# Will this change to a Trainium2 kernel pass its check?

The kernel runs 4 model parts in a row (deberta, vae, musicgen, opt350) on the 8 cores of one Trainium2 chip. It is written with Tile and Bass and kept as a source tree under src/, which a build step joins into one file. The check builds it, runs it in the instruction-level simulator with the race detector on, and compares the outputs with a reference. The source before the change passes.

## The change

~~~diff
--- a/src/deberta/attention.py
+++ b/src/deberta/attention.py
@@ -15,7 +15,7 @@
         self.wide, self.narrow = [env.banks("sa"), env.banks("sa")], env.banks("sb")
         self.early, self.late, self.acc = env.banks("t", BF), env.banks("t", BF), env.banks("o")
         self.c = {n: Counter(env.tc, f"att_{n}") for n in ("wide", "narrow", "half", "min", "exp", "early", "late", "copied", "lcopied", "product", "div", "inv", "store")}
-        self.tiles = [kt, v, *self.s, *self.p, *self.pt, *self.m, *self.low, self.inv, *self.wide, self.narrow, self.early, self.late, self.acc, *others]
+        self.tiles = [kt, v, *self.s, *self.p, *self.pt, *self.m, *self.low, self.inv, *self.wide, self.narrow, self.early, self.late, self.acc, env.consts.wide, *others]
     def scores_wide(self, u):
         c, pe, ps = self.c, self.env.nc.tensor, self.wide[u.i % 2]
         c["half"].wait(pe, u.i - 1)
@@ -87,6 +87,11 @@
         c["inv"].mark(dve.reciprocal(self.inv[:, :n], acc[:, :, E]))
         c["inv"].wait(dve, batch.number + 1)
         c["div"].mark(dve.tensor_tensor(out=self.m[batch.number % 2][:, :n, :], in0=acc[:, :, 0:E], in1=self.inv[:, :n].unsqueeze(2).to_broadcast([128, n, E]), op=ALU.mult))
+    def warm(self, n):
+        c, pe, wide = self.c, self.env.nc.tensor, self.env.consts.wide
+        c["min"].wait(pe, self.units)
+        for _ in range(n):
+            pe.matmul(self.wide[0][:, :512], lhsT=wide[:, :128], rhs=wide[:], start=True, stop=True)
     def store(self, batch):
         c, act = self.c, self.env.nc.scalar
         c["early"].wait(act, c["early"].n)
@@ -121,6 +126,8 @@
                     self.scores_narrow(ahead)
                 if behind:
                     self.copy_late(behind)
+                    if not now:
+                        self.warm(2)
                     self.product(behind)
                 if ended:
                     self.store(ended)
@@ -130,6 +137,8 @@
                 if behind and behind.slot == len(behind.batch.units) - 1:
                     ended = behind.batch
                     self.divide(ended, behind.i)
+                if i == len(flat) + 1:
+                    self.warm(4)
             early = [(self.c["store"], batches[main - 1].stored, [batches[0].send])]
             keys.update(done(self.c.values(), self.tiles + [batches[-1].send], early))
 class Batch:
--- a/src/deberta/layer.py
+++ b/src/deberta/layer.py
@@ -14,12 +14,14 @@
         inp, self.x, self.w = self.inputs, {}, {}
         inp.identify("act", "vector")
         self.bv, self.heads = inp.value_bias(), inp.head_vectors()
-        for name, i, n in (("", 2, 1), ("v", 3, 1), ("", 4, 2), ("k", 6, 2), ("q", 8, 2), ("", 0, 2)):
+        for name, i, n in (("", 2, 1), ("v", 3, 1), ("", 4, 2), ("k", 6, 2), ("q", 8, 2)):
             self.x |= inp.x_tiles(i, n)
             if name:
                 self.w[name] = inp.head_columns(name)
         inp.identify("sync")
-        self.tables = {n: inp.table(n) for n in "abr"}
+        self.tables = {"a": inp.table("a")}
+        self.x |= inp.x_tiles(0, 2)
+        self.tables |= {n: inp.table(n) for n in "br"}
     def load_rest(self):
         inp = self.inputs
         self.own_main, self.own_rest = inp.own_rows()
@@ -51,11 +53,12 @@
             else:
                 v.add(i - 1)
         k.add(768, 512)
+        inp.negate(self.tables["a"])
         for i in (0, 1):
             transpose_tile(env, xt, i, self.x[i])
             v.add(9 if i == 0 else 0)
+        self.q.rest()
         k.add(0, 256)
-        inp.negate(self.tables["a"])
         self.q.second()
         v.add(1)
         self.kt, self.v = k.t, v.v
@@ -63,7 +66,6 @@
             inp.negate(self.tables[n])
     def attend(self):
         env = self.env
-        self.q.rest()
         send, send_rest = env.arena("d_send"), env.arena("d_send_rest")
         self.mix_main, self.mix_rest = env.arena("d_mix"), env.arena("d_mix_rest")
         x = Exchange(env, [self.mix_main[:], self.mix_rest[:]], sems=2)
--- a/src/deberta/plan.py
+++ b/src/deberta/plan.py
@@ -10,7 +10,7 @@
     Buf("d_vec1", (128,), BF, "d_in", "d_in"),
     Buf("d_vec1T", (2,), F32, "d_in", "d_in"),
     Buf("d_bv", (128,), BF, "d_in", "d_in"),
-    Buf("d_qtmp", (512,), F32, "d_in", "d_att"),
+    Buf("d_qtmp", (512,), F32, "d_in", "d_in", 2),
     Buf("d_neg", (1,), F32, "d_in", "d_att"),
     Buf("d_pick", (2,), F32, "d_in", "d_att"),
     Buf("d_kT", (T,), BF, "d_in", "d_att"),
--- a/src/deberta/project.py
+++ b/src/deberta/project.py
@@ -25,7 +25,7 @@
     def __init__(self, env, w, bias, xt):
         nc = env.nc
         self.env, self.w, self.xt = env, w, xt
-        self.a, self.b, self.t = env.arena("d_qa"), env.arena("d_qb"), env.arena("d_qtmp")
+        self.a, self.b = env.arena("d_qa"), env.arena("d_qb")
         nc.gpsimd.memset(self.a[E:128, :], 0.0)
         nc.gpsimd.memset(self.b[0:E, :], 0.0)
         self.neg, self.pick = env.arena("d_neg"), env.arena("d_pick")
@@ -35,7 +35,7 @@
         out = self.a[0:E, lo : lo + n].rearrange("p (a b) -> p a b", b=128)
         self.env.nc.scalar.activation(out=out, in_=backwards(ps[0:E, :n]), func=ACT.Identity, bias=self.neg[0:E, :], scale=-SCALE)
     def _even(self, ps):
-        t = self.t[E:128, : ps.shape[1]].rearrange("p (a b) -> p a b", b=128)
+        t = self.env.arena("d_qtmp")[E:128, : ps.shape[1]].rearrange("p (a b) -> p a b", b=128)
         self.env.nc.vector.tensor_scalar(out=t, in0=backwards(ps), scalar1=self.pick[E:128, 0:1], scalar2=self.neg[E:128, :], op0=ALU.mult, op1=ALU.add)
         return t
     def _odd(self, ps, t, at):
~~~

## Review

The diff adds warm to src/deberta/attention.py, which waits on the min counter up to self.units and then writes self.wide[0] by matmul. This look starts from those hunks: how are the wide banks written, read and counted in lines 1 to 80, and where is self.units set?

~~~text
$ cat -n src/deberta/attention.py | sed -n '1,80p'
1	from src.common.consts import EVEN, ODD
2	from src.common.counters import Counter, done
3	from src.common.env import ACT, ALU, BF
4	from src.deberta.config import E, MAIN0, RT, T
5	SPLIT = 4
6	class Unit:
7	    def __init__(self, head, q, bias):
8	        self.head, self.q, self.bias = head, q, bias
9	class Attention:
10	    def __init__(self, env, kt, v, others):
11	        self.env, self.kt, self.v = env, kt, v
12	        new = lambda n: [env.arena(n), env.arena(n)]
13	        self.s, self.p, self.pt, self.m = new("d_s"), new("d_p"), new("d_pT"), new("d_mixn")
14	        self.low, self.inv = new("d_low"), env.arena("d_inv")
15	        self.wide, self.narrow = [env.banks("sa"), env.banks("sa")], env.banks("sb")
16	        self.early, self.late, self.acc = env.banks("t", BF), env.banks("t", BF), env.banks("o")
17	        self.c = {n: Counter(env.tc, f"att_{n}") for n in ("wide", "narrow", "half", "min", "exp", "early", "late", "copied", "lcopied", "product", "div", "inv", "store")}
18	        self.tiles = [kt, v, *self.s, *self.p, *self.pt, *self.m, *self.low, self.inv, *self.wide, self.narrow, self.early, self.late, self.acc, *others]
19	    def scores_wide(self, u):
20	        c, pe, ps = self.c, self.env.nc.tensor, self.wide[u.i % 2]
21	        c["half"].wait(pe, u.i - 1)
22	        for at in (0, 512):
23	            last = pe.matmul(ps[:, at : at + 512], lhsT=u.q, rhs=self.kt[:, at : at + 512], start=True, stop=True)
24	        c["wide"].mark(last)
25	    def scores_narrow(self, u):
26	        c, pe = self.c, self.env.nc.tensor
27	        c["min"].wait(pe, u.i)
28	        c["narrow"].mark(pe.matmul(self.narrow[:, :256], lhsT=u.q, rhs=self.kt[:, 1024:1280], start=True, stop=True))
29	    def minimum(self, u):
30	        c, dve, s, low = self.c, self.env.nc.vector, self.s[u.i % 2], self.low[u.i % 2]
31	        args = dict(scale=1.0, op0=ALU.add, op1=ALU.min)
32	        c["exp"].wait(dve, u.i - 1)
33	        c["wide"].wait(dve, u.i + 1)
34	        first = dve.tensor_tensor_reduce(out=s[:, :1024], in0=self.wide[u.i % 2][:], in1=u.bias[:, :1024], scalar=3.0e38, accum_out=low[:, 0:1], **args)
35	        c["half"].mark(first)
36	        c["narrow"].wait(dve, u.i + 1)
37	        c["half"].wait(dve, u.i + 1)
38	        last = dve.tensor_tensor_reduce(out=s[:, 1024:], in0=self.narrow[:, :256], in1=u.bias[:, 1024:], scalar=low[:, 0:1], accum_out=low[:, 1:2], **args)
39	        c["min"].mark(last)
40	    def weights(self, u):
41	        c, act = self.c, self.env.nc.scalar
42	        c["late"].wait(act, u.i - 1)
43	        c["min"].wait(act, u.i + 1)
44	        c["exp"].mark(act.activation(out=self.p[u.i % 2][:], in_=self.s[u.i % 2][:], func=ACT.Exp, bias=self.low[u.i % 2][:, 1:2], scale=-1.0))
45	    def turn_early(self, u, ended):
46	        c, pe, ident, n = self.c, self.env.nc.tensor, self.env.consts.ident, u.i if u else self.units
47	        c["copied"].wait(pe, n)
48	        c["store"].wait(pe, c["store"].n)
49	        if u:
50	            c["exp"].wait(pe, u.i + 1)
51	            for r in range(SPLIT):
52	                last = pe.transpose(self.early[:, 128 * r : 128 * (r + 1)], self.p[u.i % 2][:, 128 * r : 128 * (r + 1)], ident[:])
53	        if ended:
54	            c["div"].wait(pe, ended.number + 1)
55	            for i, v in enumerate(ended.units):
56	                at = 128 * (SPLIT + i)
57	                last = pe.transpose(self.early[E * v.head : E * (v.head + 1), at : at + 128], self.m[ended.number % 2][:, i, :], ident[:])
58	        c["early"].mark(last)
59	    def turn_late(self, u):
60	        c, pe = self.c, self.env.nc.tensor
61	        c["lcopied"].wait(pe, u.i)
62	        for r in range(SPLIT, RT):
63	            last = pe.transpose(self.late[:, 128 * (r - SPLIT) : 128 * (r - SPLIT + 1)], self.p[u.i % 2][:, 128 * r : 128 * (r + 1)], self.env.consts.ident[:])
64	        c["late"].mark(last)
65	    def copy_early(self, u):
66	        c, dve = self.c, self.env.nc.vector
67	        c["early"].wait(dve, u.i + 1)
68	        c["product"].wait(dve, u.i - 1)
69	        c["copied"].mark(dve.tensor_copy(out=self.pt[u.i % 2][:, : 128 * SPLIT], in_=self.early[:, : 128 * SPLIT]))
70	    def copy_late(self, u):
71	        c, act = self.c, self.env.nc.scalar
72	        c["late"].wait(act, u.i + 1)
73	        c["product"].wait(act, u.i - 1)
74	        c["lcopied"].mark(act.copy(out=self.pt[u.i % 2][:, 128 * SPLIT :], in_=self.late[:, : 128 * (RT - SPLIT)]))
75	    def product(self, u):
76	        c, pe = self.c, self.env.nc.tensor
77	        c["div"].wait(pe, u.batch.number)
78	        c["copied"].wait(pe, u.i + 1)
79	        c["lcopied"].wait(pe, u.i + 1)
80	        for r in range(RT):
~~~

Lines 19 to 39 write self.wide in scores_wide after the half count and read it in minimum before half and min; self.units is used in line 46 but not set in these lines. Following the diff hunks at warm and the loop: where do warm, product, store and done stand in the loop, and where is units set?

~~~text
$ cat -n src/deberta/attention.py | sed -n '75,150p'
75	    def product(self, u):
76	        c, pe = self.c, self.env.nc.tensor
77	        c["div"].wait(pe, u.batch.number)
78	        c["copied"].wait(pe, u.i + 1)
79	        c["lcopied"].wait(pe, u.i + 1)
80	        for r in range(RT):
81	            last = pe.matmul(self.acc[:, 65 * u.slot : 65 * u.slot + 65], lhsT=self.pt[u.i % 2][:, 128 * r : 128 * (r + 1)], rhs=self.v[:, r, u.head, :], start=r == 0, stop=r == RT - 1)
82	        c["product"].mark(last)
83	    def divide(self, batch, last_unit):
84	        c, dve, n = self.c, self.env.nc.vector, len(batch.units)
85	        c["product"].wait(dve, last_unit + 1)
86	        acc = self.acc[:, : 65 * n].rearrange("p (u c) -> p u c", c=65)
87	        c["inv"].mark(dve.reciprocal(self.inv[:, :n], acc[:, :, E]))
88	        c["inv"].wait(dve, batch.number + 1)
89	        c["div"].mark(dve.tensor_tensor(out=self.m[batch.number % 2][:, :n, :], in0=acc[:, :, 0:E], in1=self.inv[:, :n].unsqueeze(2).to_broadcast([128, n, E]), op=ALU.mult))
90	    def store(self, batch):
91	        c, act = self.c, self.env.nc.scalar
92	        c["early"].wait(act, c["early"].n)
93	        c["copied"].wait(act, c["copied"].n)
94	        for inst in batch.store(self.early[:, 128 * SPLIT :]):
95	            c["store"].mark(inst)
96	        batch.stored = c["store"].n
97	    def run(self, batches, main):
98	        flat, ended = [], None
99	        for number, b in enumerate(batches):
100	            b.number = number
101	            for slot, u in enumerate(b.units):
102	                u.i, u.slot, u.batch = len(flat), slot, b
103	                flat.append(u)
104	        self.units = len(flat)
105	        get = lambda i: flat[i] if 0 <= i < len(flat) else None
106	        keys = {}
107	        with self.env.tc.tile_critical(name="attention", done=keys):
108	            for i in range(-2, len(flat) + 2):
109	                ahead, following, now, behind = get(i + 2), get(i + 1), get(i), get(i - 1)
110	                if now:
111	                    self.weights(now)
112	                if following:
113	                    self.minimum(following)
114	                if ahead:
115	                    self.scores_wide(ahead)
116	                if now or ended:
117	                    self.turn_early(now, ended)
118	                if now:
119	                    self.copy_early(now)
120	                if ahead:
121	                    self.scores_narrow(ahead)
122	                if behind:
123	                    self.copy_late(behind)
124	                    self.product(behind)
125	                if ended:
126	                    self.store(ended)
127	                    ended = None
128	                if now:
129	                    self.turn_late(now)
130	                if behind and behind.slot == len(behind.batch.units) - 1:
131	                    ended = behind.batch
132	                    self.divide(ended, behind.i)
133	            early = [(self.c["store"], batches[main - 1].stored, [batches[0].send])]
134	            keys.update(done(self.c.values(), self.tiles + [batches[-1].send], early))
135	class Batch:
136	    def __init__(self, units, store, send):
137	        self.units, self.store, self.send = units, store, send
138	def forwards(x):
139	    return x.rearrange("p (a b) -> p a b", b=128)[:, :, ::-1]
140	def batches(env, q, tables, send, send_rest):
141	    ta, tb, tr = (tables[n] for n in "abr")
142	    act, col = env.nc.scalar, env.consts.col
143	    def store_a(first):
144	        return lambda ps: [act.copy(out=send[0:E, first : first + 4, :], in_=forwards(ps[0:E, :]))]
145	    def halves(out, src):
146	        return [act.activation(out=out(4 * h), in_=src, func=ACT.Copy, scale=col(mask, E, 128)) for h, mask in ((0, EVEN), (1, ODD))]
147	    def rest_rows(lo, hi, first, n):
148	        return send_rest[lo:hi, first : first + n, :].rearrange("p s t -> p (s t)").rearrange("p (a b) -> p a b", b=128)
149	    def store_b(ps):
150	        return halves(lambda first: send[E:128, first : first + 4, :], forwards(ps[E:128, :]))
~~~

The first lines showed the banks sa, sb, t and o and the counts, while line 46 used self.units. This look follows d_qtmp, the consts.wide name and the release list from the diff: which lines in src name them, and who uses d_qtmp?

~~~text
$ grep -rnE 'd_qtmp|consts\.wide|\.wide\b|def done|def arena|def banks|d_vec1|d_neg|\.rest\(|\.second\(|def negate|def table|def x_tiles' src
src/deberta/layer.py:59:        self.q.second()
src/deberta/layer.py:66:        self.q.rest()
src/deberta/inputs.py:14:    def x_tiles(self, i, n=1):
src/deberta/inputs.py:30:        c = Columns(self.env, "d_vec1", 2)
src/deberta/inputs.py:42:    def table(self, name):
src/deberta/inputs.py:51:    def negate(self, t):
src/deberta/project.py:28:        self.a, self.b, self.t = env.arena("d_qa"), env.arena("d_qb"), env.arena("d_qtmp")
src/deberta/project.py:31:        self.neg, self.pick = env.arena("d_neg"), env.arena("d_pick")
src/deberta/plan.py:10:    Buf("d_vec1", (128,), BF, "d_in", "d_in"),
src/deberta/plan.py:11:    Buf("d_vec1T", (2,), F32, "d_in", "d_in"),
src/deberta/plan.py:13:    Buf("d_qtmp", (512,), F32, "d_in", "d_att"),
src/deberta/plan.py:14:    Buf("d_neg", (1,), F32, "d_in", "d_att"),
src/deberta/attention.py:15:        self.wide, self.narrow = [env.banks("sa"), env.banks("sa")], env.banks("sb")
src/deberta/attention.py:18:        self.tiles = [kt, v, *self.s, *self.p, *self.pt, *self.m, *self.low, self.inv, *self.wide, self.narrow, self.early, self.late, self.acc, *others]
src/deberta/attention.py:20:        c, pe, ps = self.c, self.env.nc.tensor, self.wide[u.i % 2]
src/deberta/attention.py:34:        first = dve.tensor_tensor_reduce(out=s[:, :1024], in0=self.wide[u.i % 2][:], in1=u.bias[:, :1024], scalar=3.0e38, accum_out=low[:, 0:1], **args)
src/schedule.py:73:    v.second(rest.step)
src/common/counters.py:12:def done(counters, tiles, early=()):
src/common/consts.py:27:        self.wide = new("c_wide")
src/common/consts.py:28:        nc.vector.memset(self.wide[:], 0.0)
src/common/consts.py:47:            env.nc.tensor.matmul(ps[:, :512], lhsT=self.wide[:, :128], rhs=self.wide[:], start=True, stop=True)
~~~

Line 104 sets units to len(flat); line 133 onwards follows the last warm, which marks no counter; consts.py line 28 writes consts.wide and line 47 reads it. Hazards: warm's uncounted writes and c_wide reads after release, d_qtmp slots and bytes, moved loads. From d_qtmp and rest in the grep: how do the lines of project.py hold t?

~~~text
$ cat -n src/deberta/project.py | sed -n '1,80p'
1	from src.common.consts import EVEN, ODD
2	from src.common.env import ACT, ALU, BF, F32
3	from src.deberta.config import D, E, KD, MAIN0, RT, SCALE, T
4	def transpose_tile(env, xt, i, x):
5	    nc = env.nc
6	    ps = env.banks("t", BF, D)
7	    for k in range(KD):
8	        nc.tensor.transpose(ps[:, 128 * k : 128 * (k + 1)], x[:, 128 * k : 128 * (k + 1)], env.consts.ident[:])
9	    nc.vector.tensor_copy(out=xt[:, :, 128 * i : 128 * (i + 1)], in_=ps[:].rearrange("p (k t) -> p k t", k=KD))
10	def _project(env, w, xt, lo, n):
11	    ps = env.banks("m")
12	    for k in range(KD):
13	        env.nc.tensor.matmul(ps[:, :n], lhsT=w[:, k, 0:128], rhs=xt[:, k, lo : lo + n], start=k == 0, stop=k == KD - 1)
14	    return ps
15	def backwards(x):
16	    return x.rearrange("p (a b) -> p a b", b=128)[:, :, ::-1]
17	class Keys:
18	    def __init__(self, env, w, bias, xt):
19	        self.env, self.w, self.bias, self.xt = env, w, bias, xt
20	        self.t = env.arena("d_kT")
21	    def add(self, lo, n):
22	        ps = _project(self.env, self.w, self.xt, lo, n)
23	        self.env.nc.scalar.activation(out=self.t[:, lo : lo + n], in_=ps[:, :n], func=ACT.Identity, bias=self.bias, scale=1.0)
24	class Queries:
25	    def __init__(self, env, w, bias, xt):
26	        nc = env.nc
27	        self.env, self.w, self.xt = env, w, xt
28	        self.a, self.b, self.t = env.arena("d_qa"), env.arena("d_qb"), env.arena("d_qtmp")
29	        nc.gpsimd.memset(self.a[E:128, :], 0.0)
30	        nc.gpsimd.memset(self.b[0:E, :], 0.0)
31	        self.neg, self.pick = env.arena("d_neg"), env.arena("d_pick")
32	        nc.vector.tensor_scalar_mul(self.neg[:], bias, -SCALE)
33	        nc.vector.tensor_scalar_mul(self.pick[:], env.consts.rank[:, EVEN : ODD + 1], -SCALE)
34	    def _head_a(self, ps, lo, n):
35	        out = self.a[0:E, lo : lo + n].rearrange("p (a b) -> p a b", b=128)
36	        self.env.nc.scalar.activation(out=out, in_=backwards(ps[0:E, :n]), func=ACT.Identity, bias=self.neg[0:E, :], scale=-SCALE)
37	    def _even(self, ps):
38	        t = self.t[E:128, : ps.shape[1]].rearrange("p (a b) -> p a b", b=128)
39	        self.env.nc.vector.tensor_scalar(out=t, in0=backwards(ps), scalar1=self.pick[E:128, 0:1], scalar2=self.neg[E:128, :], op0=ALU.mult, op1=ALU.add)
40	        return t
41	    def _odd(self, ps, t, at):
42	        out = self.b[E:128, at : at + ps.shape[1]].rearrange("p (a b) -> p a b", b=128)
43	        self.env.nc.vector.scalar_tensor_tensor(out=out, in0=backwards(ps), scalar=self.pick[E:128, 1:2], in1=t, op0=ALU.mult, op1=ALU.add)
44	    def first(self):
45	        ps = _project(self.env, self.w, self.xt, MAIN0, 512)
46	        self._head_a(ps, MAIN0, 512)
47	        self.kept = self._even(ps[E:128, :])
48	    def second(self):
49	        ps = _project(self.env, self.w, self.xt, MAIN0 + 512, 512)
50	        self._head_a(ps, MAIN0 + 512, 512)
51	        self._odd(ps[E:128, :], self.kept, 0)
52	    def rest(self):
53	        ps = _project(self.env, self.w, self.xt, 0, 256)
54	        self._head_a(ps, 0, 256)
55	        self._odd(ps[E:128, 128:256], self._even(ps[E:128, 0:128]), 512)
56	class Values:
57	    def __init__(self, env, w, bias, xt):
58	        self.env, self.w, self.bias, self.xt = env, w, bias, xt
59	        self.v = env.arena("d_v")
60	        env.nc.vector.memset(self.v[:, :, :, E : E + 1], 1.0)
61	    def add(self, i):
62	        ps = self.env.banks("m")
63	        for k in range(KD):
64	            self.env.nc.tensor.matmul(ps[:, :128], lhsT=self.xt[:, k, 128 * i : 128 * (i + 1)], rhs=self.w[:, k, 0:128], start=k == 0, stop=k == KD - 1)
65	        pair = lambda x: x.rearrange("p (h e) -> p h e", h=2)
66	        self.env.nc.vector.tensor_add(out=self.v[:, i, :, 0:E], in0=pair(ps[:, :128]), in1=pair(self.bias[:]))
~~~

The grep showed rest at layer.py line 66 and second at line 59, and d_qtmp in plan.py line 13. This look follows the layer.py hunks: in which order do the loads, projections, negates and attention stand, and which tiles are passed on to Attention?

~~~text
$ cat -n src/deberta/layer.py | sed -n '1,80p'
1	from src.common.env import ACT
2	from src.common.exchange import Collect, Exchange
3	from src.deberta.attention import Attention, batches
4	from src.deberta.config import KD, MAIN0, OWN_MAIN, OWN_REST, T
5	from src.deberta.inputs import Inputs
6	from src.deberta.mlp import Main
7	from src.deberta.project import Keys, Queries, Values, transpose_tile
8	from src.deberta.rest import Rest
9	class Layer:
10	    def __init__(self, env):
11	        self.env = env
12	        self.inputs = Inputs(env)
13	    def load_first(self):
14	        inp, self.x, self.w = self.inputs, {}, {}
15	        inp.identify("act", "vector")
16	        self.bv, self.heads = inp.value_bias(), inp.head_vectors()
17	        for name, i, n in (("", 2, 1), ("v", 3, 1), ("", 4, 2), ("k", 6, 2), ("q", 8, 2), ("", 0, 2)):
18	            self.x |= inp.x_tiles(i, n)
19	            if name:
20	                self.w[name] = inp.head_columns(name)
21	        inp.identify("sync")
22	        self.tables = {n: inp.table(n) for n in "abr"}
23	    def load_rest(self):
24	        inp = self.inputs
25	        self.own_main, self.own_rest = inp.own_rows()
26	        self.mlp_w = {"wo": inp.output_weight()}
27	        self.cols, self.vectors = inp.vectors()
28	        self.mlp_w["up"], self.mlp_w["down"] = inp.mlp_weights()
29	    def project(self):
30	        env, inp = self.env, self.inputs
31	        xt = env.arena("d_xT")
32	        for i in (2, 3):
33	            transpose_tile(env, xt, i, self.x[i])
34	        inp.arrange(self.w["v"])
35	        v = Values(env, self.w["v"], self.bv, xt)
36	        v.add(2)
37	        for i in (4, 5):
38	            transpose_tile(env, xt, i, self.x[i])
39	            v.add(i - 1)
40	        self.heads.turn()
41	        inp.arrange(self.w["k"])
42	        k = Keys(env, self.w["k"], self.heads["k"], xt)
43	        self.q = Queries(env, self.w["q"], self.heads["q"], xt)
44	        k.add(256, 512)
45	        v.add(5)
46	        for i in (6, 7, 8, 9):
47	            transpose_tile(env, xt, i, self.x[i])
48	            if i == 6:
49	                inp.arrange(self.w["q"])
50	                self.q.first()
51	            else:
52	                v.add(i - 1)
53	        k.add(768, 512)
54	        for i in (0, 1):
55	            transpose_tile(env, xt, i, self.x[i])
56	            v.add(9 if i == 0 else 0)
57	        k.add(0, 256)
58	        inp.negate(self.tables["a"])
59	        self.q.second()
60	        v.add(1)
61	        self.kt, self.v = k.t, v.v
62	        for n in "br":
63	            inp.negate(self.tables[n])
64	    def attend(self):
65	        env = self.env
66	        self.q.rest()
67	        send, send_rest = env.arena("d_send"), env.arena("d_send_rest")
68	        self.mix_main, self.mix_rest = env.arena("d_mix"), env.arena("d_mix_rest")
69	        x = Exchange(env, [self.mix_main[:], self.mix_rest[:]], sems=2)
70	        self.load_rest()
71	        att = Attention(env, self.kt, self.v, [self.q.a, self.q.b, *self.tables.values(), env.consts.ident, env.consts.rank])
72	        att.run(batches(env, self.q, self.tables, send, send_rest), 3)
73	        x.scatter(self.mix_main[:], send[:].rearrange("p s t -> p (s t)"), 0)
74	        x.scatter(self.mix_rest[:], send_rest[:].rearrange("p s t -> p (s t)"), 1)
75	        x.close()
76	        self.cols.turn()
77	        self.main = Main(env, self.mlp_w, self.cols, self.vectors)
78	        self.rest = Rest(env, self.mlp_w, self.cols)
79	        env.nc.scalar.preload_act_table(ACT.Gelu_apprx_tanh)
80	    def collect(self, rows):
~~~

The grep placed d_qtmp at plan.py line 13 with stages d_in to d_att, where the diff has d_in to d_in with a count of two. Which stages and sizes do the other buffers of plan.py have, and what else lies in d_att?

~~~text
$ cat -n src/deberta/plan.py | sed -n '1,60p'
1	from src.common.arena import Buf
2	from src.common.env import BF, F32
3	from src.deberta.config import D, KD, KF, OWN_MAIN, OWN_REST, RT, T
4	from src.deberta.inputs import WA, WB, WR
5	BUFFERS = [
6	    Buf("d_x", (2, D), BF, "d_in", "d_in", 6),
7	    Buf("d_xT", (KD, T), BF, "d_in", "d_att"),
8	    *(Buf(f"d_w{n}", (KD, 192), BF, "d_in", "d_in") for n in "kv"),
9	    Buf("d_wq", (KD, 192), BF, "d_in", "d_att"),
10	    Buf("d_vec1", (128,), BF, "d_in", "d_in"),
11	    Buf("d_vec1T", (2,), F32, "d_in", "d_in"),
12	    Buf("d_bv", (128,), BF, "d_in", "d_in"),
13	    Buf("d_qtmp", (512,), F32, "d_in", "d_att"),
14	    Buf("d_neg", (1,), F32, "d_in", "d_att"),
15	    Buf("d_pick", (2,), F32, "d_in", "d_att"),
16	    Buf("d_kT", (T,), BF, "d_in", "d_att"),
17	    Buf("d_qa", (T,), BF, "d_in", "d_att"),
18	    Buf("d_qb", (640,), BF, "d_in", "d_att"),
19	    Buf("d_v", (RT, 2, 65), BF, "d_in", "d_att"),
20	    *(Buf(f"d_bias_{n}", (w,), BF, "d_in", "d_att") for n, w in (("a", WA), ("b", WB), ("r", WR))),
21	    Buf("d_s", (T,), F32, "d_att", "d_att", 2),
22	    Buf("d_p", (T,), BF, "d_att", "d_att", 2),
23	    Buf("d_pT", (T,), BF, "d_att", "d_att", 2),
24	    Buf("d_low", (2,), F32, "d_att", "d_att", 2),
25	    Buf("d_inv", (4,), F32, "d_att", "d_att"),
26	    Buf("d_mixn", (4, 64), BF, "d_att", "d_att", 2),
27	    Buf("d_send", (8, OWN_MAIN), BF, "d_att", "d_att"),
28	    Buf("d_send_rest", (8, OWN_REST), BF, "d_att", "d_att"),
29	    Buf("d_mix", (8, OWN_MAIN), BF, "d_att", "d_mlp"),
30	    Buf("d_mix_rest", (8, OWN_REST), BF, "d_att", "d_mlp"),
31	    Buf("d_own", (D,), BF, "d_in", "d_mlp"),
32	    Buf("d_own_rest", (D,), BF, "d_in", "d_mlp"),
33	    Buf("d_wo", (8, D), BF, "d_in", "d_mlp"),
34	    Buf("d_up", (KD, KF * 128), BF, "d_in", "v2"),
35	    Buf("d_down", (KF, D), BF, "d_in", "v3"),
36	    Buf("d_vec2", (128,), BF, "d_in", "d_att"),
37	    Buf("d_vec2T", (60,), F32, "d_att", "v3"),
38	    Buf("d_rows", (2, D), BF, "d_in", "d_mlp"),
39	    Buf("dm_t", (D,), BF, "d_mlp", "v1"),
40	    Buf("dm_x1T", (KD, OWN_MAIN), BF, "d_mlp", "d_mlp"),
41	    Buf("dm_hid", (KF, OWN_MAIN), BF, "d_mlp", "d_mlp"),
42	    Buf("dm_y", (D,), BF, "v1", "v3"),
43	    *(Buf(f"dr_{n}", (KD, OWN_REST), t, "d_mlp", "v3") for n, t in (("z", F32), ("c", F32), ("w", BF), ("x1T", BF), ("yT", BF))),
44	    Buf("dr_hid", (KF, OWN_REST), BF, "v1", "v3"),
45	    Buf("dr_y", (D,), BF, "v2", "m1"),
46	]
~~~

The grep before placed done at counters.py line 12 without its body, and gave no definition of arena or banks. Over all of src, which lines define the arena, bank, Buf and stage mechanisms, and which lines allocate banks or name done, tile_critical or c_wide?

~~~text
$ grep -rnE 'arena =|banks =|class Buf|class Arena|class Banks|def (place|alloc|free|release|new|tile|stage)|tile_critical|\.banks\(|done\(|c_wide|def __call__|"sa"' src
src/opt350/layer.py:32:        nc, ps = self.env.nc, self.env.banks("a")
src/opt350/layer.py:39:        first, ps = ps is None, self.env.banks("a") if ps is None else ps
src/opt350/layer.py:77:        ps = env.banks("t", BF, D)
src/opt350/attention.py:8:        ps = env.banks("t", BF, 8 * S)
src/opt350/attention.py:29:    ps = env.banks("m")
src/opt350/attention.py:36:    s = env.banks("a")
src/opt350/attention.py:48:    tp = env.banks("a")
src/opt350/attention.py:52:    o = env.banks("m")
src/opt350/attention.py:57:    pl = env.banks("a")
src/main.py:20:def tile_stack_deberta_vae_musicgen_opt350_kernel(tc, ins, outs):
src/deberta/mlp.py:16:            ps = self.env.banks("a")
src/deberta/mlp.py:53:        pipeline(env, "up", groups, [env.banks("m") for _ in range(4)], [w, x, self.hid, self.cols.t])
src/deberta/mlp.py:62:        ps = env.banks("t", BF, D)
src/deberta/project.py:6:    ps = env.banks("t", BF, D)
src/deberta/project.py:11:    ps = env.banks("m")
src/deberta/project.py:62:        ps = self.env.banks("m")
src/deberta/rest.py:27:        w, ident, ps = self.w["wo"], self.env.consts.ident, self.env.banks("m")
src/deberta/rest.py:40:            ps = env.banks("m")
src/deberta/rest.py:47:        ps = env.banks("r")
src/deberta/rest.py:56:        ps = env.banks("t", BF, D)
src/deberta/attention.py:15:        self.wide, self.narrow = [env.banks("sa"), env.banks("sa")], env.banks("sb")
src/deberta/attention.py:16:        self.early, self.late, self.acc = env.banks("t", BF), env.banks("t", BF), env.banks("o")
src/deberta/attention.py:107:        with self.env.tc.tile_critical(name="attention", done=keys):
src/deberta/attention.py:134:            keys.update(done(self.c.values(), self.tiles + [batches[-1].send], early))
src/musicgen/layer.py:60:        banks = [env.banks("a") for _ in HALVES]
src/musicgen/layer.py:98:        self.hid, sums = self.buf("hid"), env.banks("g")
src/musicgen/layer.py:112:        pipeline(env, "m_up", groups, [env.banks("m"), env.banks("m")], [self.w["up"], ht, self.hid])
src/vae/layer.py:37:        ps = env.banks("t", BF, 4 * KC)
src/vae/layer.py:101:        ps = env.banks("t", BF, C)
src/vae/layer.py:107:        ps = env.banks("t", BF, C)
src/vae/groups.py:25:        ps = env.banks("g")
src/vae/groups.py:38:        ps = env.banks("g")
src/vae/groups.py:58:    def tile(self, k):
src/vae/conv.py:3:    banks = [env.banks("m") for _ in range(KC)]
src/vae/attention.py:27:        ps = env.banks("t", BF, C)
src/vae/attention.py:39:        ps = env.banks("m")
src/vae/attention.py:51:    nc, ident, pt, o = env.nc, env.consts.ident, env.arena("v_pT"), env.banks("g")
src/vae/attention.py:53:        ps = env.banks("t", BF, 512)
src/vae/attention.py:66:        ps = env.banks("t", BF, 256)
src/vae/weights.py:25:            ps = env.banks("t", BF, C)
(70 lines in all)
~~~

The plan printed d_qtmp as 512 F32 in d_in to d_att with one slot; the bank and arena definitions did not show. From env.banks and env.arena: what do the lines of src/common/arena.py say of banks, arena, slots and tags?

~~~text
$ grep -rnE 'arena|bank|Buf\(|def |first|last|bufs|stage|PSUM|c_wide' src/common/arena.py
5:    def __init__(self, name, cols, dtype, first, last, bufs=1):
6:        self.name, self.cols, self.dtype, self.bufs = name, tuple(cols), dtype, bufs
7:        self.first, self.last = first, last
12:        self.size = self.slot * bufs
13:def place(bufs, stages, limit):
14:    at = {s: i for i, s in enumerate(stages)}
15:    span = {b.name: (at[b.first], at[b.last]) for b in bufs}
16:    assert len(span) == len(bufs), "two buffers share a name"
17:    order = sorted(bufs, key=lambda b: (-(b.size * (1 + span[b.name][1] - span[b.name][0])), -b.size, b.name))
31:def peaks(bufs, stages):
32:    at = {s: i for i, s in enumerate(stages)}
33:    return {s: sum(b.size for b in bufs if at[b.first] <= i <= at[b.last]) for i, s in enumerate(stages)}
35:    def __init__(self, env, pool, bufs, stages, limit):
37:        self.bufs = {b.name: b for b in bufs}
38:        self.offsets = place(bufs, stages, limit)
39:        self.top = max(self.offsets[b.name] + b.size for b in bufs)
40:    def __call__(self, name):
41:        b = self.bufs[name]
42:        return self.pool.tile([128, *b.cols], b.dtype, name=name, offset=self.offsets[name], bufs=b.bufs)
45:    def __init__(self, pool, roles):
47:    def __call__(self, role, dtype=F32, cols=None):
48:        first, width, slots = self.roles[role]
50:        return self.pool.tile([128, cols], dtype, name=f"ps_{role}", tag=f"ps_{role}", offset=first * self.BANK, bufs=slots)
~~~

Line 12 of counters.py starts done, which line 134 of attention.py calls with the counters and the tile list. Which waits does done give to each tile, and how do Counter.mark and Counter.wait treat instructions that mark nothing, such as those of warm?

~~~text
$ cat -n src/common/counters.py | sed -n '1,40p'
1	class Counter:
2	    def __init__(self, tc, name):
3	        self.sem, self.n, self.seen = tc.alloc_semaphore(name), 0, {}
4	    def mark(self, inst):
5	        inst.then_inc(self.sem, 1)
6	        self.n += 1
7	        return self.n
8	    def wait(self, engine, n):
9	        if n > self.seen.get(id(engine), 0):
10	            self.seen[id(engine)] = n
11	            engine.wait_ge(self.sem, n)
12	def done(counters, tiles, early=()):
13	    out = {(c.sem, c.n): list(tiles) for c in counters}
14	    for c, n, some in early:
15	        out[(c.sem, n)] = out.get((c.sem, n), []) + list(some)
16	    return out
~~~

The grep showed consts.py line 28 setting c_wide and line 47 reading it by matmul into a bank. This look, from the diff's consts.wide: how wide is it, which engine fills it, who else uses it, and how do the earlier warming matmuls hold their bank?

~~~text
$ cat -n src/common/consts.py | sed -n '1,60p'
1	import numpy as np
2	import concourse.bass as bass
3	from concourse.masks import make_identity
4	from src.common.arena import Buf
5	from src.common.env import ALU, BF, F32
6	EVEN, ODD, LEFT_OK, RIGHT_OK, FIRST = 0, 1, 2, 3, 4
7	SEL_LEFT, SEL_RIGHT, SEL_OWN = 8, 16, 24
8	WIDTH = 32
9	def rank_table():
10	    t = np.zeros((8, WIDTH), np.float32)
11	    for r in range(8):
12	        t[r, EVEN], t[r, ODD] = float(r % 2 == 0), float(r % 2)
13	        t[r, LEFT_OK], t[r, RIGHT_OK] = float(r > 0), float(r < 7)
14	        t[r, FIRST] = float(r == 0)
15	        if r > 0:
16	            t[r, SEL_LEFT + r - 1] = 1.0
17	        if r < 7:
18	            t[r, SEL_RIGHT + r + 1] = 1.0
19	        t[r, SEL_OWN + r] = 1.0
20	    return t
21	def make_flip(nc, t):
22	    nc.gpsimd.memset(t[:], 0.0)
23	    nc.gpsimd.affine_select(out=t[:], in_=t[:], pattern=[[1, 128]], compare_op=ALU.not_equal, fill=1.0, base=-127, channel_multiplier=1)
24	class Consts:
25	    def __init__(self, env):
26	        nc, new = env.nc, env.arena
27	        self.wide = new("c_wide")
28	        nc.vector.memset(self.wide[:], 0.0)
29	        self.ident, self.identf, self.flip = new("c_ident"), new("c_identf"), new("c_flip")
30	        make_identity(nc, self.ident[:])
31	        make_identity(nc, self.identf[:])
32	        make_flip(nc, self.flip)
33	        self.one, self.ones = new("c_one"), new("c_ones")
34	        self.onesf = new("c_onesf")
35	        nc.gpsimd.memset(self.onesf[:], 1.0)
36	        self.minus_half, self.rank = new("c_half"), new("c_rank")
37	        self.row = new("c_row")
38	        nc.vector.memset(self.row[:], 1.0)
39	        nc.vector.memset(self.one[:], 1.0)
40	        nc.vector.memset(self.ones[:], 1.0)
41	        nc.vector.memset(self.minus_half[:], -0.5)
42	        table = nc.inline_tensor(rank_table(), name="rank_table")
43	        nc.gpsimd.dma_start(out=self.rank[:], in_=table[bass.ds(nc.gpsimd.partition_id(), 1), :].to_broadcast([128, WIDTH]))
44	    def warm(self, env, n):
45	        ps = env.banks("w")
46	        for _ in range(n):
47	            env.nc.tensor.matmul(ps[:, :512], lhsT=self.wide[:, :128], rhs=self.wide[:], start=True, stop=True)
48	    def col(self, i, lo=0, hi=128):
49	        return self.rank[lo:hi, i : i + 1]
50	def buffers(first, last):
51	    sizes = (("ident", 128, BF), ("identf", 128, F32), ("flip", 128, BF), ("one", 1, F32), ("row", 128, BF), ("wide", 512, BF), ("ones", 128, BF), ("onesf", 128, F32), ("half", 1, F32), ("rank", WIDTH, F32))
52	    return [Buf(f"c_{name}", (n,), dtype, first, last) for name, n, dtype in sizes]
~~~

Consts.py gives wide 512 BF columns filled by nc.vector, and counters.py lines 12 to 16 hand every tile to each counter's final value, with unmarked warm outside. Arena and bank tiles take fixed offsets. Open: room in d_in with d_qtmp doubled, and who shares sa. From place's limit: what stages, limit, sizes, outside d_in buffers and bank roles stand in src?

~~~text
$ grep -rnE '^(D|KD|KF|E|T|RT|WA|WB|WR|OWN_MAIN|OWN_REST|MAIN0)\b.*=|Buf\(f?"[^d].*"d_in"|STAGES|limit|LIMIT|buffers\("|"sa": |sa=|ROLES|roles' src
src/opt350/config.py:2:KD = D // 128
src/opt350/config.py:4:KF = OWN_FF // 128
src/stages.py:1:STAGES = ("d_in", "d_att", "d_mlp", "v1", "v2", "v3", "m1", "m2", "m3", "o1", "o2")
src/deberta/config.py:1:T, D, E, FF = 1280, 768, 64, 3072
src/deberta/config.py:2:KD, KF, RT = D // 128, FF // 128, T // 128
src/deberta/config.py:5:MAIN0, MAIN, REST = 256, 1024, 256
src/deberta/config.py:6:OWN_MAIN, OWN_REST = 128, 32
src/deberta/inputs.py:5:WA, WB, WR = 2432, 1664, 1280
src/musicgen/config.py:1:T, D, DM, E, FF = 128, 1024, 768, 64, 4096
src/musicgen/config.py:2:KD, KM = D // 128, DM // 128
src/musicgen/config.py:4:KF = OWN_FF // 128
src/vae/config.py:1:T, C, GROUPS = 1024, 512, 32
src/schedule.py:13:from src.stages import STAGES
src/schedule.py:19:ROLES = {
src/schedule.py:23:    "sa": (4, 2, 2),
src/schedule.py:39:        env.arena = Arena(env, arena, [*buffers(STAGES[0], STAGES[-1]), *DEBERTA, *VAE, *MUSICGEN, *OPT350], STAGES, ARENA_BYTES)
src/schedule.py:40:        env.banks = Banks(banks, ROLES)
src/common/arena.py:13:def place(bufs, stages, limit):
src/common/arena.py:27:        assert offset + b.size <= limit, f"no room for {b.name}: {b.size} bytes from {offset}, limit {limit}"
src/common/arena.py:35:    def __init__(self, env, pool, bufs, stages, limit):
src/common/arena.py:38:        self.offsets = place(bufs, stages, limit)
src/common/arena.py:45:    def __init__(self, pool, roles):
src/common/arena.py:46:        self.pool, self.roles = pool, roles
src/common/arena.py:48:        first, width, slots = self.roles[role]
src/common/heads.py:2:E = 64
~~~

The grep gave sa as (4, 2, 2), the stage order, and widths for sizing d_in; place asserts against ARENA_BYTES at schedule.py line 39, whose value did not show. Still open: which roles share banks 4 to 7, what the limit is, and what stands between project and attend?

~~~text
$ cat -n src/schedule.py | sed -n '14,76p'
14	from src.vae import layer as vae
15	from src.vae.config import HALO, KC, OWN
16	from src.vae.plan import BUFFERS as VAE
17	SMALL_SLOTS = 4
18	ARENA_BYTES = 188 * 1024
19	ROLES = {
20	    "t": (0, 1, 2),
21	    "o": (2, 1, 1),
22	    "sb": (3, 1, 1),
23	    "sa": (4, 2, 2),
24	    "a": (2, 1, 2),
25	    "g": (2, 1, 1),
26	    "r": (3, 1, 1),
27	    "m": (4, 1, 4),
28	    "w": (4, 1, 4),
29	}
30	def run_all(env):
31	    tc = env.tc
32	    with (
33	        tc.tile_pool(name="small", bufs=SMALL_SLOTS) as small,
34	        tc.tile_pool(name="arena", bufs=1) as arena,
35	        tc.tile_pool(name="banks", bufs=1, space=MemoryType.PSUM) as banks,
36	        tc.manual_schedule(),
37	    ):
38	        env.small_pool = small
39	        env.arena = Arena(env, arena, [*buffers(STAGES[0], STAGES[-1]), *DEBERTA, *VAE, *MUSICGEN, *OPT350], STAGES, ARENA_BYTES)
40	        env.banks = Banks(banks, ROLES)
41	        stages(env)
42	def stages(env):
43	    d, v, m, o = deberta.Layer(env), vae.Layer(env), musicgen.Layer(env), opt350.Layer(env)
44	    env.stream = Stream(env)
45	    d.load_first()
46	    env.consts = Consts(env)
47	    env.consts.warm(env, 8)
48	    hold = env.stream.hold
49	    d.project()
50	    d.attend()
51	    hold(d.mix_main[:])
52	    v.w.convs()
53	    v.w.projections()
54	    m.weights.outputs()
55	    d.main.attention_output(d.mix_main, d.own_main)
56	    v.prepare()
57	    d.main.up()
58	    rest = Filler(env.tc)
59	    rest.add(d.rest.attention_output(d.mix_rest, d.own_rest))
60	    d.main.down(rest.step)
61	    rest.drain()
62	    v.w.turn()
63	    v.share_first(d.main.t, d.cols["g_m"], d.cols["b_m"])
64	    rest.add(d.rest.mlp())
65	    d.main.result(v.xh[:, :, HALO : HALO + OWN], KC)
66	    rest.step(2)
67	    hold(v.got[:8])
68	    m.weights.source()
69	    v.first(rest.step)
70	    rest.step(2)
71	    hold(v.got[:8])
72	    m.weights.projections()
73	    v.second(rest.step)
74	    rest.add(v.w.turn_keys(), first=True)
75	    rest.step(5)
76	    hold(v.all[:])
~~~

Schedule.py puts roles m and w on banks 4 to 7 beside sa, sets the limit at 188 * 1024, and runs d.attend directly after d.project. Left open: PE-to-PE order at the detector, inputs.py's queues, and exact placement. Does the check find a race on bank 4, or a lack of room?

## Verdict

1. The change adds unmarked warm matmuls into wide[0], moves rest() before k.add(0, 256), moves table a's load and negate, and gives d_qtmp two slots ending at d_in.
2. Warm against readers: minimum (attention.py 33-39) reads wide before marking half, waits for half, then marks min. Warm waits for min at units, which line 104 sets to len(flat), so both wide tiles have been read. The minimum for the last unit is issued at i = len(flat) - 2, ahead of warm on the loop, so no cycle shows.
3. Warm(4) follows the last PE mark, in turn_early. Done (counters.py 12-16) does not cover it. Roles m and w share banks 4 to 7 (schedule.py 23-28). A later matmul on nc.tensor likely follows in PE order; product (80-81) already chains unmarked matmuls on one bank. The detector's rule was not read, so this weighs most and remains open.
4. c_wide spans STAGES[0] to STAGES[-1] (schedule.py 39), so its bytes are not given away.
5. d_qtmp: first() takes one slot and keeps it, rest() takes the other, second() reads the kept one. Two allocations meet two slots, before attend.
6. rest() reads xt columns 0 to 256, which transpose_tile has filled for tiles 0 and 1.
7. Room: d_qtmp grows by 2048 bytes in d_in and leaves d_att; exact placement under 188 * 1024 was not worked out. Likely fits.
8. The load and negate queues in inputs.py were not read; likely harmless.

Forecast: passes.

## The check

~~~text
tile_stack_deberta_vae_musicgen_opt350.py: 39 modules, 1950 lines
Relative error of output 0 in the simulator: 3.900e-03
Relative error of output 1 in the simulator: 4.738e-03
Relative error of output 2 in the simulator: 5.710e-03
Relative error of output 3 in the simulator: 1.147e-02
1 passed
~~~

## What the pass rests on

The changed kernel passed, so none of the open points fired. Its min wait looks redundant: turn_early waits for exp at len(flat), which weights marks after min. The second d_qtmp slot then lets the kept tile live through rest(). What does lib/concourse/tile.py say on slots and release?

~~~text
$ grep -rnE 'def release|def tile\(|waiting for tile slot|released|release_|deadlock' lib/concourse/tile.py
(library or docs, not printed)
~~~

For d_qtmp, this grep goes to the pages: what do the docs say of a pool's bufs and slots?

~~~text
$ grep -rnE 'bufs|slot|deadlock' docs
(library or docs, not printed)
~~~

In tile.py the grep pointed to line 93, on slot states where scheduling would deadlock, and to line 1581, the tile method; docs/trainium-docs/trace-analysis.md line 104 ties bufs to simultaneous copies. This look follows line 93: which slot states does it concern?

~~~text
$ cat -n lib/concourse/tile.py | sed -n '76,110p'
(library or docs, not printed)
~~~

The grep gave line 1581 of tile.py as the start of a method named tile; arena.py line 42 calls the tile method of its pool, with bufs and a fixed offset. How does this method describe reuse of a slot?

~~~text
$ cat -n lib/concourse/tile.py | sed -n '1581,1650p'
(library or docs, not printed)
~~~

Lines 88 to 99 of tile.py concern unseeded slots, and lines 1581 to 1647 a single-tile helper, so neither shows the pool's own reuse rule. Does the kernel still build when d_qtmp has one slot, with rest() allocating it between first() and second()?

The second slot of d_qtmp lets the tile from first() stay live while rest() fills another. first() stores its tile as self.kept, and second() reads it by _odd after rest() has run. With one slot, the tile of rest() has to wait until kept is released, which needs the read in second(), yet that read stands behind the work of rest() on nc.vector. Tile's scheduler should find that wait for a slot impossible and stop the build with a deadlock.

~~~diff
--- a/src/deberta/plan.py
+++ b/src/deberta/plan.py
@@ -10,7 +10,7 @@
     Buf("d_vec1", (128,), BF, "d_in", "d_in"),
     Buf("d_vec1T", (2,), F32, "d_in", "d_in"),
     Buf("d_bv", (128,), BF, "d_in", "d_in"),
-    Buf("d_qtmp", (512,), F32, "d_in", "d_in", 2),
+    Buf("d_qtmp", (512,), F32, "d_in", "d_in"),
     Buf("d_neg", (1,), F32, "d_in", "d_att"),
     Buf("d_pick", (2,), F32, "d_in", "d_att"),
     Buf("d_kT", (T,), BF, "d_in", "d_att"),
~~~

Likely a deadlock at the build: Tile's scheduler should report waiting for a tile slot of d_qtmp, since the tile of rest() needs the slot that kept holds until second(). The simulator likely never starts.

~~~text
tile_stack_deberta_vae_musicgen_opt350.py: 39 modules, 1950 lines
E   concourse.bass_interp.DeadlockException: Deadlock detected!
E   Tile d_qtmp_431 (needed by I-432, InstTensorScalarPtr from src/deberta/project.py:39) is waiting for a slot of tag 'offset=93696 bytes=2048 bufs=1 align_bytes=32' of pool 'arena' (bufs=1); all of that tag's slots are held by d_qtmp_332.
E   If the tiles on a line above must be live at the same time, raise bufs= for their tag or give some of them another tag.
E   If tiles on the same bytes must be live at the same time, give one of them other bytes, for example with offset= or a larger ring window.
Core 0 deadlocked waiting for tile slot d_qtmp_431 (space=SB, bytes=262144, tag=Some("offset=93696 bytes=2048 bufs=1 align_bytes=32_arena_98")) in I-432
(cores stuck: [0]; every core's waits and its program are in check.log)
1 failed
~~~

## Why

In src/deberta/project.py, first() keeps its d_qtmp tile as self.kept, and in the changed order second() reads it after rest() has allocated and written another d_qtmp tile. The two slots in src/deberta/plan.py let both tiles live at once. With that count alone put back to one, Tile's scheduler stopped the build with a deadlock: d_qtmp_431, written at project.py line 39, waited for a slot that d_qtmp_332 held. No run isolates warm's wait for att_min, its matmuls after the last counter mark, or the new order of table a's load and negate. One d_qtmp allocation with one slot passed before the change, two overlapping allocations with two slots passed after it, and two overlapping allocations with one slot failed.

Read before the verdict: src/deberta/attention.py:1-80, src/deberta/attention.py:75-150, src/deberta/project.py:1-80, src/deberta/layer.py:1-80, src/deberta/plan.py:1-60, src/common/counters.py:1-40, src/common/consts.py:1-60, src/schedule.py:14-76.
